# Will this change to a Trainium2 kernel pass its check?

The kernel runs 3 model parts in a row (gptneo, difft, gpt2xl) on the 8 cores of one Trainium2 chip. It is written with Tile and Bass and kept as a source tree under src/, which a build step joins into one file. The check builds it, runs it in the instruction-level simulator with the race detector on, and compares the outputs with a reference. The source before the change passes.

## The change

~~~diff
--- a/src/common/consts.py
+++ b/src/common/consts.py
@@ -4,7 +4,7 @@
 from src.common.stream import Load, landed
 from src.loads import J
 NEG = -1e30
-IDENT, MASK_D, MASK_F, SEL16, ROT, SELX, SEL6, HEADS, SEQ, COLS = 0, 128, 256, 384, 400, 496, 544, 552, 680, 728
+IDENT, MASK_D, MASK_F, SEL16, ROT, SELX, SEL6, SUM, HSEL, COLS = 0, 128, 256, 384, 400, 496, 544, 552, 808, 810
 def table():
     t = np.zeros((128, COLS), np.float32)
     i, j = np.arange(128)[:, None], np.arange(128)[None, :]
@@ -16,8 +16,9 @@
         t[48 + f, ROT + f], t[f, ROT + 48 + f] = -1, 1
         t[2 * f + 1, SELX + f] = 1
     t[:, SEL6 : SEL6 + 6] = i % 6 == np.arange(6)[None, :]
-    t[:, HEADS : HEADS + 128] = i % 2 == j // 64
-    t[:, SEQ : SEQ + 48] = i // 2 == np.arange(48)[None, :]
+    for half in range(2):
+        t[:, SUM + 128 * half : SUM + 128 * half + 128] = (i % 64 == j % 64) & (j // 64 == half)
+        t[:, HSEL + half] = np.arange(128) // 64 == half
     return t
 def loads(k):
     return [Load("cst", k.m.cst[:], k.nc.inline_tensor(table(), name="cst_table")[:, :])]
@@ -27,7 +28,7 @@
     m.sel16 = m.cb[:, SEL16 : SEL16 + 16]
     m.rot = m.cb[:96, ROT : ROT + 96]
     m.selx, m.sel6 = m.cb[:, SELX : SELX + 48], m.cb[:48, SEL6 : SEL6 + 6]
-    m.headsel, m.own_seq = m.cb[:96, HEADS : HEADS + 128], m.cb[:96, SEQ : SEQ + 48]
+    m.sumsel = [m.cb[:, SUM + 128 * half : SUM + 128 * half + 128] for half in range(2)]
 def fill(k):
     k.dve.memset(k.m.ones[:], 1.0)
     k.dve.memset(k.m.eps[:], EPS).then_inc(k.s.cst_v, 1)
@@ -36,6 +37,7 @@
     m, s, dve = k.m, k.s, k.dve
     landed(dve, k, J["cst"])
     dve.tensor_copy(out=m.ident[:], in_=m.cst[:, IDENT : IDENT + 128])
+    dve.tensor_copy(out=m.hsel[:], in_=m.cst[:, HSEL : HSEL + 2])
     dve.tensor_copy(out=m.cb[:], in_=m.cst[:]).then_inc(s.cst_v, 1)
     for eng in (k.pe, k.act, k.pool):
         eng.wait_ge(s.cst_v, 2)
--- a/src/gpt2xl/attn.py
+++ b/src/gpt2xl/attn.py
@@ -1,86 +1,108 @@
 from src.common.ctx import ACT, ALU, AX, BF16, G
 from src.common.stream import landed
-from src.gpt2xl.config import B, E, HP, S, SCALE
+from src.gpt2xl.config import B, E, H, HP, S, SCALE
 from src.gpt2xl.keys import SLOTS
 from src.loads import J
-R = 2 * B
+def heads(k, h):
+    return k.act.copy if h < 2 else k.dve.tensor_copy
 def scores(k, at, n):
     m, s, pe, dve = k.m, k.s, k.pe, k.dve
-    pe.wait_ge(s.q_v, 4)
+    dve.wait_ge(s.in_v, 6)
+    dve.memset(m.ptd[:], 0.0).then_inc(s.xa_v, 1)
+    pe.wait_ge(s.q_v, 6)
     for u in (at["keys", SLOTS - 2], at["keys", SLOTS - 1]):
         pe.wait_ge(s.gfree[u % G], u // G + 1)
+    for sp in range(2):
+        for b in range(B):
+            last = pe.matmul(k.bank[4 + sp][:, b * 8 : b * 8 + 8], m.x_k[:, b * 2 + sp, :], m.qd[:, b, :, :], start=True, stop=True)
+    last.then_inc(s.xa_pe, 1)
+    for eng in (k.act, dve):
+        eng.wait_ge(s.xa_pe, 1)
+    for h in range(H):
+        q = slice(32 * h, 32 * h + 32)
+        for sp in range(2):
+            src = k.bank[4 + sp][q, : B * 8].rearrange("p (b h u) -> p h u b", h=H, u=2)[:, h]
+            last = heads(k, h)(out=m.x_s[q, 2 * sp : 2 * sp + 2, :], in_=src)
+        if h % 2:
+            last.then_inc((s.xa_a, s.xa_v)[h // 2], 1)
+    pe.wait_ge(s.xa_v, 2)
+    pe.wait_ge(s.xa_a, 1)
+    for u in range(4):
+        pe.transpose(k.bank[6][:B, u * S : u * S + S], m.x_s[:, u, :], m.ident[:])
     for hp in range(HP):
-        for b in range(B):
-            col = (hp * B + b) * 2
-            last = pe.matmul(k.bank[4][:, col : col + 2], m.x_k[:, b * HP + hp, :], m.qd[:, hp, b, :], start=True, stop=True)
-    last.then_inc(s.xa_pe, 1)
-    dve.wait_ge(s.xa_pe, 1)
-    dve.tensor_copy(out=m.x_s[:].rearrange("s g r -> s (g r)"), in_=k.bank[4][:, : HP * R]).then_inc(s.xa_v, 1)
-    for hp in range(HP):
-        pe.matmul(k.bank[5][:R, 256 + hp : 257 + hp], m.kd[:, hp, :], m.ones[:, 0:1], start=True, stop=True)
-    pe.wait_ge(s.xa_v, 1)
-    for hp in range(HP):
-        last = pe.transpose(k.bank[5][:R, hp * S : hp * S + S], m.x_s[:, hp, :], m.ident[:])
+        last = pe.matmul(k.bank[4][:B, hp * 2 : hp * 2 + 2], m.kd[:, hp, :], m.hsel[:], start=True, stop=True)
     last.then_inc(s.xa_pe, 1)
 def softmax(k, at, n):
     m, s, act, dve = k.m, k.s, k.act, k.dve
-    past = k.bank[5][:R, : HP * S].rearrange("r (g s) -> r g s", g=HP)
-    me = k.bank[5][:R, 256 : 256 + HP]
+    past = k.bank[6][:B, :].rearrange("b (u h t) -> b h u t", u=4, h=H)
+    me = k.bank[4][:B, :H]
     dve.wait_ge(s.xa_pe, 2)
-    dve.reduce_max(out=m.x_mx[:], in_=past, axis=AX.X).then_inc(s.xa_v, 1)
-    dve.wait_ge(s.xa_v, 2)
+    dve.tensor_reduce(out=m.x_mx[:], in_=past, axis=AX.XY, op=ALU.max).then_inc(s.xa_v, 1)
+    dve.wait_ge(s.xa_v, 3)
     dve.tensor_tensor(out=m.x_m2[:], in0=m.x_mx[:], in1=me, op=ALU.max).then_inc(s.xa_v, 1)
-    dve.wait_ge(s.xa_v, 3)
+    dve.wait_ge(s.xa_v, 4)
     dve.tensor_scalar(out=m.x_nm[:], in0=m.x_m2[:], scalar1=-SCALE, scalar2=None, op0=ALU.mult).then_inc(s.xa_v, 1)
-    dve.wait_ge(s.xa_v, 4)
+    dve.wait_ge(s.xa_v, 5)
     dve.scalar_tensor_tensor(out=m.x_t[:], in0=me, scalar=SCALE, in1=m.x_nm[:], op0=ALU.mult, op1=ALU.add).then_inc(s.xa_v, 1)
     act.wait_ge(s.xa_v, 5)
-    for hp in range(HP):
-        act.activation(
-            out=m.x_p[:, hp, :], in_=past[:, hp, :], func=ACT.Exp, scale=SCALE, bias=m.x_nm[:, hp : hp + 1], accum_out=m.x_r[:, hp : hp + 1]
-        ).then_inc(s.xa_a, 1)
+    for h in range(H):
+        last = act.activation(
+            out=m.x_p[:, :, h, :], in_=past[:, h], func=ACT.Exp, scale=SCALE, bias=m.x_nm[:, h : h + 1], accum_out=m.x_r[:, h : h + 1]
+        )
+    last.then_inc(s.xa_a, 1)
+    act.wait_ge(s.xa_v, 6)
     act.activation(out=m.x_es[:], in_=m.x_t[:], func=ACT.Exp).then_inc(s.xa_a, 1)
     dve.wait_ge(s.xa_a, 3)
     dve.tensor_tensor(out=m.x_den[:], in0=m.x_r[:], in1=m.x_es[:], op=ALU.add).then_inc(s.xa_v, 1)
-    dve.wait_ge(s.xa_v, 6)
+    dve.wait_ge(s.xa_v, 7)
     dve.reciprocal(out=m.x_ri[:], in_=m.x_den[:]).then_inc(s.xa_v, 1)
-    dve.wait_ge(s.xa_v, 7)
+    dve.wait_ge(s.xa_v, 8)
+    ri = m.x_ri[:].unsqueeze(1).unsqueeze(3).to_broadcast([B, 4, H, 32])
+    dve.tensor_tensor(out=m.x_p[:], in0=m.x_p[:], in1=ri, op=ALU.mult).then_inc(s.xa_v, 1)
+    dve.tensor_tensor(out=m.x_psf[:], in0=m.x_es[:], in1=m.x_ri[:], op=ALU.mult).then_inc(s.xa_v, 1)
+    dve.wait_ge(s.xa_v, 10)
+    dve.tensor_copy(out=m.x_psx[:], in_=m.x_psf[:].unsqueeze(2).to_broadcast([B, H, E])).then_inc(s.xa_v, 1)
+def mix(k, at, n):
+    m, s, pe, act, dve = k.m, k.s, k.pe, k.act, k.dve
+    pT = k.bank[5][:].bitcast(BF16)
+    pe.wait_ge(s.xa_v, 9)
+    for u in range(4):
+        pe.transpose(pT[:, u * B : u * B + B], m.x_p[:, u].rearrange("b h t -> b (h t)"), m.identb[:B, :B])
+    pe.wait_ge(s.xa_v, 11)
     for hp in range(HP):
-        dve.tensor_scalar(out=m.x_p[:, hp, :], in0=m.x_p[:, hp, :], scalar1=m.x_ri[:, hp : hp + 1], scalar2=None, op0=ALU.mult).then_inc(s.xa_v, 1)
-    dve.tensor_tensor(out=m.x_psf[:], in0=m.x_es[:], in1=m.x_ri[:], op=ALU.mult).then_inc(s.xa_v, 1)
-def mix(k, at, n):
-    m, s, pe, dve = k.m, k.s, k.pe, k.dve
-    pe.wait_ge(s.xa_v, 10)
-    pT = k.bank[6][:].bitcast(BF16)
-    for hp in range(HP):
-        last = pe.transpose(pT[:, hp * R : hp * R + R], m.x_p[:, hp, :], m.identb[:R, :R])
+        last = pe.transpose(pT[:, (4 + hp) * B : (5 + hp) * B], m.x_psx[:, 2 * hp : 2 * hp + 2, :].rearrange("b h e -> b (h e)"), m.identb[:B, :B])
     last.then_inc(s.xa_pe, 1)
-    dve.wait_ge(s.xa_v, 10)
-    for hp in range(HP):
-        dve.tensor_scalar(out=m.dm[:, hp, :], in0=m.own_seq, scalar1=m.x_psf[:, hp : hp + 1], scalar2=None, op0=ALU.mult).then_inc(s.xa_v, 1)
-    dve.wait_ge(s.xa_pe, 3)
-    dve.tensor_copy(out=m.x_pT[:].rearrange("s g r -> s (g r)"), in_=pT[:, : HP * R]).then_inc(s.xa_v, 1)
+    for eng in (act, dve):
+        eng.wait_ge(s.xa_pe, 3)
+    for h in range(H):
+        q = slice(32 * h, 32 * h + 32)
+        last = heads(k, h)(out=m.ptd[q, :, :, h].rearrange("p b u -> p u b"), in_=pT[q, : 4 * B].rearrange("p (u b) -> p u b", u=4))
+        if h % 2:
+            last.then_inc((s.xa_a, s.xa_v)[h // 2], 1)
+    dve.wait_ge(s.xa_a, 4)
+    dve.tensor_tensor(
+        out=m.x_tv[:], in0=pT[:, 4 * B : 6 * B], in1=m.x_qkv[:, 2 * HP :, :].rearrange("p g b -> p (g b)"), op=ALU.mult
+    ).then_inc(s.xa_v, 1)
     landed(pe, k, J["x_v"])
-    pe.wait_ge(s.xa_v, 13)
-    pe.matmul(k.bank[6][:, : HP * B], m.headsel, m.dm[:].rearrange("r g b -> r (g b)"), start=True, stop=True).then_inc(s.xa_pe, 1)
-    for hp in range(HP):
-        for b in range(B):
-            col = (hp * B + b) * 2
-            last = pe.matmul(k.bank[4][:, col : col + 2], m.x_v[:, b, hp * 128 : hp * 128 + 128], m.x_pT[:, hp, 2 * b : 2 * b + 2], start=True, stop=True)
+    pe.wait_ge(s.xa_a, 4)
+    pe.wait_ge(s.xa_v, 12)
+    for b in range(B):
+        for sp in range(2):
+            rhs = m.ptd[:, b, 2 * sp : 2 * sp + 2, :]
+            last = pe.matmul(k.bank[4][:, b * 8 : b * 8 + 8], m.x_v[:, b * 2 + sp, :], rhs, start=sp == 0, stop=sp == 1)
     last.then_inc(s.xa_pe, 1)
-    dve.wait_ge(s.xa_pe, 4)
-    dve.tensor_tensor(
-        out=m.x_tv[:], in0=k.bank[6][:, : HP * B], in1=m.x_qkv[:, 2 * HP :, :].rearrange("p g b -> p (g b)"), op=ALU.mult
-    ).then_inc(s.xa_v, 1)
-    dve.wait_ge(s.xa_v, 14)
+    for half, (eng, copy, sem) in enumerate(((act, act.copy, s.xa_a), (dve, dve.tensor_copy, s.xa_v))):
+        q = slice(E * half, E * half + E)
+        eng.wait_ge(s.xa_pe, 4)
+        copy(out=m.x_x[q, :, :], in_=k.bank[4][q, : B * 8].rearrange("p (b u h) -> p u h b", u=2, h=H)[:, half]).then_inc(sem, 1)
+    pe.wait_ge(s.xa_a, 5)
+    pe.wait_ge(s.xa_v, 14)
+    for half in range(2):
+        last = pe.matmul(k.bank[6][:, : HP * B], m.sumsel[half], m.x_x[:, half::2, :], start=half == 0, stop=half == 1)
+    last.then_inc(s.xa_pe, 1)
     dve.wait_ge(s.xa_pe, 5)
-    for half in range(2):
-        part = slice(half * E, half * E + E)
-        past = k.bank[4][part, : HP * R].rearrange("p (g b h) -> p g b h", g=HP, h=2)[:, :, :, half]
-        dve.tensor_tensor(
-            out=m.x_mix[part, :, :], in0=past, in1=m.x_tv[part, :].rearrange("p (g b) -> p g b", g=HP), op=ALU.add
-        ).then_inc(s.xa_v, 1)
-    dve.wait_ge(s.xa_v, 16)
+    dve.tensor_tensor(out=m.x_mix[:].rearrange("p g b -> p (g b)"), in0=k.bank[6][:, : HP * B], in1=m.x_tv[:], op=ALU.add).then_inc(s.xa_v, 1)
+    dve.wait_ge(s.xa_v, 15)
     dve.tensor_scalar(
         out=m.x_mix[E:, HP - 1, :], in0=m.x_mix[E:, HP - 1, :], scalar1=m.x_core[E:, 6:7], scalar2=None, op0=ALU.mult
     ).then_inc(s.xa_v, 1)
--- a/src/gpt2xl/blocks.py
+++ b/src/gpt2xl/blocks.py
@@ -19,7 +19,7 @@
     exchange.scatter_rows(k, part, k.m.x_recv[:], rx, exchange.buffer(k, x)[1], A)
     return n
 def oproj(k, at, n):
-    k.pe.wait_ge(k.s.xa_v, 17)
+    k.pe.wait_ge(k.s.xa_v, 16)
     landed(k.pe, k, J["x_wo"])
     return partial(k, n, [k.m.x_mix[:, hp, :] for hp in range(HP)], [k.m.x_wo[:, hp, :] for hp in range(HP)], E["x0"], k.s.a2a_x0)
 def up(k, at, n):
@@ -28,6 +28,7 @@
     act.preload_act_table_set("gelu_apprx_tanh_and_others")
     pe.wait_ge(s.ag_g, 16)
     landed(pe, k, J["x_up"])
+    landed(pe, k, J["x_up_4"])
     pe.wait_ge(s.gfree[b], n // G)
     for c2 in range(M):
         w = 128 if c2 < M - 1 else LAST
--- a/src/gpt2xl/enter.py
+++ b/src/gpt2xl/enter.py
@@ -51,9 +51,9 @@
         dve.wait_ge(s.gfull[b], (n + half) // G + 1)
         dve.wait_ge(s.in_v, 4 + half)
         ps = k.bank[b][:P, : 8 * B].rearrange("p (c t) -> p c t", c=8)
-        dve.tensor_tensor(out=m.x_ta[:], in0=ps, in1=cols(G_A + 8 * half, 8, B), op=ALU.mult).then_inc(s.gfree[b], 1)
+        dve.tensor_tensor(out=m.x_ta[:P], in0=ps, in1=cols(G_A + 8 * half, 8, B), op=ALU.mult).then_inc(s.gfree[b], 1)
         dve.wait_ge(s.gfree[b], (n + half) // G + 1)
-        dve.tensor_tensor(out=m.x_h[:, half * 8 : half * 8 + 8, :], in0=m.x_ta[:], in1=cols(B_A + 8 * half, 8, B), op=ALU.add).then_inc(s.in_v, 1)
+        dve.tensor_tensor(out=m.x_h[:, half * 8 : half * 8 + 8, :], in0=m.x_ta[:P], in1=cols(B_A + 8 * half, 8, B), op=ALU.add).then_inc(s.in_v, 1)
     b = (n + 2) % G
     dve.wait_ge(s.gfull[b], (n + 2) // G + 1)
     dve.tensor_tensor(
--- a/src/gpt2xl/keys.py
+++ b/src/gpt2xl/keys.py
@@ -1,8 +1,8 @@
 from src.common.ctx import BF16, G
 from src.common.stream import landed
-from src.gpt2xl.config import B, HP
+from src.gpt2xl.config import B
 from src.loads import J
-SLOTS = B * HP // 8
+SLOTS = B * 2 // 8
 def turn(k, at, n, u):
     at["keys", u] = n
     m, s, pe = k.m, k.s, k.pe
--- a/src/gpt2xl/plan.py
+++ b/src/gpt2xl/plan.py
@@ -2,9 +2,8 @@
 from concourse import bass
 from src.common import arena
 from src.common.ctx import BF16, F32
-from src.common.stream import RING, Load
-from src.gpt2xl.config import A, B, C, COLS, D, E, H, HID, HP, LAST, M, P, S, STEP, VECS4
-from src.loads import J
+from src.common.stream import Load
+from src.gpt2xl.config import A, B, C, COLS, D, E, H, HID, HP, LAST, M, P, STEP, VECS4
 def core_table():
     t = np.zeros((8, 128, 8), np.float32)
     for r in range(8):
@@ -13,21 +12,23 @@
         t[r, :, A] = r == 7
     return t.reshape(8 * 128, 8)
 def matrices(k, keys, qkv, out, up, down):
-    arena.row(k, keys, ("x_k", [S, B * HP, 128], BF16))
+    arena.row(k, keys, ("x_k", [128, B * 2, 128], BF16))
     arena.row(k, qkv, ("x_wq", [P, C, COLS], BF16), ("x_wk", [P, C, COLS], BF16), ("x_wv", [P, C, COLS], BF16))
-    arena.row(k, qkv, ("x_v", [S, B, H * E], BF16))
+    arena.row(k, qkv, ("x_v", [128, B * 2, 128], BF16))
     arena.row(k, up, ("x_up", [P, C, HID], BF16))
     arena.row(k, down, ("x_dn", [128, M, D], BF16))
     return arena.row(k, out, ("x_wo", [128, HP, D], BF16), ("yrow", [80, 2048], BF16))
 def work(k, at):
+    at = arena.row(k, at, ("xo", [16, 1536], BF16))
+    arena.row(k, at, ("ptd", [128, B, 4, H], BF16))
     return arena.row(
         k, at,
-        ("x3n", [128, D], BF16), ("xo", [16, 1536], BF16), ("x_h", [P, C, B], BF16), ("x_bn", [128, 4, 6], F32), ("x_mv", [128, 2], F32),
-        ("x_ln", [128, 1], F32), ("x_rs", [128, 1], F32), ("x_ta", [P, 8, B], F32), ("x_own", [P, C, A], F32), ("x_qkv", [128, 6, B], F32),
-        ("qd", [128, HP, B, 2], BF16), ("kd", [128, HP, B * 2], F32), ("x_s", [S, HP, B * 2], F32), ("x_p", [96, HP, S], BF16),
-        ("x_pT", [S, HP, 96], BF16), ("dm", [96, HP, B], BF16), ("x_mx", [96, HP], F32), ("x_m2", [96, HP], F32), ("x_nm", [96, HP], F32),
-        ("x_r", [96, HP], F32), ("x_t", [96, HP], F32), ("x_es", [96, HP], F32), ("x_den", [96, HP], F32), ("x_ri", [96, HP], F32),
-        ("x_psf", [96, HP], F32), ("x_tv", [128, HP * B], F32), ("x_mix", [128, HP, B], BF16), ("x_h2", [P, 8, C, A], BF16),
+        ("x_ta", [128, 8, B], F32), ("x3n", [128, D], BF16), ("x_h", [P, C, B], BF16), ("x_bn", [128, 4, 6], F32), ("x_mv", [128, 2], F32),
+        ("x_ln", [128, 1], F32), ("x_rs", [128, 1], F32), ("x_own", [P, C, A], F32), ("x_qkv", [128, 6, B], F32),
+        ("qd", [128, B, H, 2], BF16), ("kd", [128, HP, B], F32), ("x_s", [128, 4, B], F32), ("x_p", [B, 4, H, 32], BF16),
+        ("x_psx", [B, H, E], BF16), ("x_x", [128, H, B], BF16), ("x_mx", [B, H], F32), ("x_m2", [B, H], F32), ("x_nm", [B, H], F32),
+        ("x_r", [B, H], F32), ("x_t", [B, H], F32), ("x_es", [B, H], F32), ("x_den", [B, H], F32), ("x_ri", [B, H], F32),
+        ("x_psf", [B, H], F32), ("x_tv", [128, HP * B], F32), ("x_mix", [128, HP, B], BF16), ("x_h2", [P, 8, C, A], BF16),
         ("x_pre", [128, M, B], F32), ("x_hid", [128, M, B], BF16), ("y2T", [P, C, A], BF16),
     )
 def small(k):
@@ -41,28 +42,23 @@
         Load("x_b_up", m.vrow4[6:VECS4, :], vec("b_up")[: HID - LAST].rearrange("(c p) -> c p", p=128)),
         Load("x_b_last", m.vrow5[:], vec("b_up")[HID - LAST :].rearrange("(c p) -> c p", c=1)),
     ]
-def past(k, name):
-    dst = k.nc.dram_tensor(f"past_{name}", [S, B, H * E], BF16)
-    setattr(k, f"past_{name}", dst)
-    src = k.ins[f"gpt2xl_{name}_past"].rearrange("b h s e -> s b h e")
-    head = lambda h: src[:, :, bass.ds(k.pid * 3 + h, 1), :].rearrange("s b h e -> s b (h e)")
-    return [Load(f"{name}{h}", dst[:, :, h * E : h * E + E], head(h)) for h in range(H)]
-def copied(k, name):
-    return [(k.s.ld[J[f"{name}{h}"] % RING], 16 * (J[f"{name}{h}"] // RING + 1)) for h in range(H)]
-def past_loads(k):
-    return [*past(k, "k"), *past(k, "v")]
+def cache(k, name, dst, gate):
+    src = k.ins[f"gpt2xl_{name}_past"][:, bass.ds(k.pid * 3, H), :, :].rearrange("b h (t u) e -> (h t) b (u e)", u=4)
+    return [Load(f"x_{name}", dst.rearrange("p (b u) e -> p b (u e)", u=2), src, gate)]
+def tall(name, dst, src, gate):
+    return [Load(name, dst[:96], src[:96], gate), Load(name + "_4", dst[96:], src[96:], gate)]
 def rows(k, name):
     return k.ins["gpt2xl_w_" + name].rearrange("(c p) n -> p c n", p=P)
 def qkv_loads(k, gate):
-    return [Load("x_w" + n, getattr(k.m, "x_w" + n)[:], rows(k, n)[:, :, bass.ds(k.pid * STEP, COLS)], gate) for n in "qkv"]
+    return [ld for n in "qkv" for ld in tall("x_w" + n, getattr(k.m, "x_w" + n)[:], rows(k, n)[:, :, bass.ds(k.pid * STEP, COLS)], gate)]
 def out_load(k, gate):
     return [Load("x_wo", k.m.x_wo[:], k.ins["gpt2xl_w_o"][bass.ds(k.pid * STEP, COLS), :].rearrange("(c p) n -> p c n", p=128), gate)]
 def key_load(k, gate):
-    return [Load("x_k", k.m.x_k[:].rearrange("s b e -> s (b e)"), k.past_k[:, :, :].rearrange("s b e -> s (b e)"), gate + copied(k, "k"))]
+    return cache(k, "k", k.m.x_k[:], gate)
 def value_load(k, gate):
-    return [Load("x_v", k.m.x_v[:].rearrange("s b e -> s (b e)"), k.past_v[:, :, :].rearrange("s b e -> s (b e)"), gate + copied(k, "v"))]
+    return cache(k, "v", k.m.x_v[:], gate)
 def up_load(k, gate):
-    return [Load("x_up", k.m.x_up[:], rows(k, "up"), gate)]
+    return tall("x_up", k.m.x_up[:], rows(k, "up"), gate)
 def down_loads(k, gate):
     down = k.ins["gpt2xl_w_down"]
     return [
--- a/src/gpt2xl/qkv.py
+++ b/src/gpt2xl/qkv.py
@@ -10,6 +10,7 @@
     pe.wait_ge(s.gfree[b], n // G)
     for part, w in enumerate((m.x_wq, m.x_wk, m.x_wv)):
         landed(pe, k, J["x_w" + "qkv"[part]])
+        landed(pe, k, J["x_w" + "qkv"[part] + "_4"])
         for hp in range(HP):
             col = (part * HP + hp) * B
             for c in range(C):
@@ -23,10 +24,9 @@
     dve.wait_ge(s.gfree[b], n // G + 1)
     dve.wait_ge(s.q_v, 1)
     for half in range(2):
-        part = slice(half * E, half * E + E)
-        dve.tensor_copy(out=m.qd[part, :, :, half], in_=m.x_qkv[part, 0:HP, :]).then_inc(s.q_v, 1)
-    dve.wait_ge(s.q_v, 3)
-    key = m.x_qkv[:, HP : 2 * HP, :].unsqueeze(3).to_broadcast([128, HP, B, 2])
-    dve.tensor_tensor(out=m.kd[:].rearrange("p g (b h) -> p g b h", h=2), in0=m.qd[:], in1=key, op=ALU.mult).then_inc(s.q_v, 1)
+        for par in range(HP):
+            dst = m.qd[half * E : half * E + E, :, par::2, half].rearrange("p b g -> p g b")
+            dve.tensor_copy(out=dst, in_=m.x_qkv[par * E : par * E + E, 0:HP, :]).then_inc(s.q_v, 1)
+    dve.tensor_tensor(out=m.kd[:], in0=m.x_qkv[:, 0:HP, :], in1=m.x_qkv[:, HP : 2 * HP, :], op=ALU.mult).then_inc(s.q_v, 1)
     return n + 1
 
--- a/src/layout.py
+++ b/src/layout.py
@@ -15,7 +15,7 @@
     k.base = (k.nc.sbuf_usable_end - k.nc.sbuf_bytes_remaining + 31) // 32 * 32
     part = arena.row(
         k, 0,
-        ("cb", [128, consts.COLS], BF16), ("ident", [128, 128], F32), ("ones", [128, 128], F32), ("eps", [128, 1], F32),
+        ("cb", [128, consts.COLS], BF16), ("ident", [128, 128], F32), ("hsel", [128, 2], F32), ("ones", [128, 128], F32), ("eps", [128, 1], F32),
         ("vc1", [128, neo.VECS], F32), ("vc2", [128, dif.VECS], F32), ("vc3", [xl.P, xl.VECS], F32), ("vc4", [128, xl.VECS4], F32), ("vc5", [xl.LAST, 1], F32),
         ("lamc", [dif.E, 4], F32), ("lamp", [dif.E, 2], F32), ("lame", [128, 2], F32), ("cutv", [128, 2], F32),
         ("x_core", [128, 8], F32), ("selown", [128, xl.A], BF16), ("x3", [128, xl.D], BF16),
--- a/src/loads.py
+++ b/src/loads.py
@@ -3,10 +3,9 @@
     "x2", "wo",
     "d_g_a", "d_g_m", "lam", "x_core", "x_g_a", "x_b_a", "x_b_o", "x_g_m", "x_b_m", "x_b_down", "x_b_q", "x_b_k", "x_b_v", "x_b_up", "x_b_last",
     "x3", "up0", "up1", "x4", "dn0", "dn1",
-    "cos0", "cos1", "sin0", "sin1", "g_h", "d_wq", "d_wk", "d_wv", "d_wo", "x_wq", "x_wk", "x_wv",
-    "k0", "k1", "k2", "k3", "v0", "v1", "v2", "v3",
+    "cos0", "cos1", "sin0", "sin1", "g_h", "d_wq", "d_wk", "d_wv", "d_wo", "x_wq", "x_wq_4", "x_wk", "x_wk_4", "x_wv", "x_wv_4",
     "d_gate", "d_up", "d_dn",
-    "x_wo", "x_k", "x_v", "x_up", "x_dn", "x_dl",
+    "x_wo", "x_k", "x_v", "x_up", "x_up_4", "x_dn", "x_dl",
 )
 J = {name: j for j, name in enumerate(ORDER)}
 
--- a/src/schedule.py
+++ b/src/schedule.py
@@ -68,7 +68,7 @@
     up, down = (lambda g, j: (ffn.up, g, j)), (lambda g, u: (ffn.down, g, u))
     n = go(
         k, at, n, (attn.scores, 4), (attn.weights, 4), (attn.mix, 4), up(0, 0), (oproj.tile, 4), (load, dplan.attention_loads, ("o", 4)),
-        (load, xplan.qkv_loads, ("o", 4)), (load, lambda k: xplan.past_loads(k)), up(0, 1), up(0, 2), (exchange.attn_fold, 1), up(0, 3),
+        (load, xplan.qkv_loads, ("o", 4)), up(0, 1), up(0, 2), (exchange.attn_fold, 1), up(0, 3),
         (exchange.attn_norm, 1, True), down(0, 0), down(0, 1), (exchange.attn_fold, 2), down(0, 2), down(0, 3), (exchange.attn_norm, 2, True),
         *(down(0, u) for u in range(4, 8)),
     )
--- a/src/sections.py
+++ b/src/sections.py
@@ -1,3 +1,4 @@
+from concourse import mybir
 from src.common import arena
 from src.common.ctx import BF16
 TOKENS = ((640, 2048), (512, 1536), (48, 1600))
@@ -15,6 +16,9 @@
         eng.nop().then_inc(s.fin, 1)
 def store(k):
     o, sp = k.outs, k.sp
+    with k.tc.manual_schedule(engines={mybir.EngineType.SP}):
+        _stores(k, o, sp)
+def _stores(k, o, sp):
     for out, src, tiles in ((o[0], k.y0s, 5), (o[1], k.y1s, 4)):
         for t in range(tiles):
             rows = out[t * 128 : t * 128 + 128, :].rearrange("(s a) d -> s a d", s=8)
~~~

## Review

The first question is how src/layout.py stacks the tiles into rows and which tiles lie beside each other in memory.

~~~text
$ cat -n src/layout.py | sed -n '1,51p'
1	from src.common import arena, consts, sems
2	from src.common.ctx import BF16, F32
3	from src.difft import config as dif
4	from src.difft import plan as dplan
5	from src.gpt2xl import config as xl
6	from src.gpt2xl import plan as xplan
7	from src.gptneo import config as neo
8	from src.gptneo import plan as nplan
9	def take(k):
10	    sems.take(k)
11	    place(k)
12	    arena.banks(k)
13	    consts.views(k)
14	def place(k):
15	    k.base = (k.nc.sbuf_usable_end - k.nc.sbuf_bytes_remaining + 31) // 32 * 32
16	    part = arena.row(
17	        k, 0,
18	        ("cb", [128, consts.COLS], BF16), ("ident", [128, 128], F32), ("ones", [128, 128], F32), ("eps", [128, 1], F32),
19	        ("vc1", [128, neo.VECS], F32), ("vc2", [128, dif.VECS], F32), ("vc3", [xl.P, xl.VECS], F32), ("vc4", [128, xl.VECS4], F32), ("vc5", [xl.LAST, 1], F32),
20	        ("lamc", [dif.E, 4], F32), ("lamp", [dif.E, 2], F32), ("lame", [128, 2], F32), ("cutv", [128, 2], F32),
21	        ("x_core", [128, 8], F32), ("selown", [128, xl.A], BF16), ("x3", [128, xl.D], BF16),
22	        ("ex_sq", [128, 512], F32), ("ex_ta", [128, 512], F32), ("ex_st", [128, 64], F32), ("ex_mm", [128, 64], F32),
23	        ("ex_var", [128, 32], F32), ("ex_ln", [128, 32], F32), ("ex_rs", [128, 32], F32), ("hown0", [128, 512], BF16), ("hown1", [128, 512], BF16),
24	        ("res", [128, neo.C, neo.T * neo.A], F32), ("y0T", [128, neo.C, neo.T * neo.A], BF16),
25	    )
26	    recv = arena.row(k, part, ("part0", [128, 2, 2048], BF16), ("part1", [128, 2, 2048], BF16))
27	    arena.row(k, part, ("cst", [128, consts.COLS], F32), ("vrow0", [32, 128], BF16))
28	    arena.row(
29	        k, recv + 16384,
30	        ("vrow1", [neo.VECS - 32, 128], BF16), ("vrow2", [dif.VECS, 128], BF16), ("lamr", [4, dif.E], BF16),
31	        ("vrow3", [xl.VECS, xl.P], BF16), ("vrow4", [xl.VECS4, 128], BF16), ("vrow5", [1, xl.LAST], BF16),
32	    )
33	    gather = arena.row(k, recv, ("recv", [128, 5, 2048], BF16))
34	    arena.row(k, recv + 1024, ("d_recv", [128, 5, dif.D], BF16))
35	    arena.row(k, recv + 16384, ("x_recv", [xl.B, xl.D], BF16))
36	    front = arena.row(
37	        k, gather, ("hT0", [128, 8, 16, 32], BF16), ("hT1", [128, 8, 16, 32], BF16), ("hT2", [128, 8, 16, 16], BF16), ("hid", [128, 8, 2, 128], BF16)
38	    )
39	    arena.row(k, gather + 12288, ("xrow", [80, 2048], BF16))
40	    arena.row(k, gather + 4096, ("d_h0", [128, 8, 12, 16], BF16))
41	    arena.row(k, gather + 8192, ("d_h1", [128, 8, 12, 32], BF16))
42	    arena.row(k, gather + 16384, ("d_h2", [128, 8, 12, 16], BF16))
43	    up = nplan.front(k, front)
44	    down, end = nplan.ffn(k, up, up + 32768)
45	    qkv = dplan.attention(k, front)
46	    first = qkv + 24576
47	    ends = [dplan.first(k, first) - up, dplan.gates(k, up) - down, dplan.work(k, down) - end]
48	    ends.append(xplan.matrices(k, front, qkv, first, up, gather) - up)
49	    ends.append(xplan.work(k, down + 12800) - end)
50	    print("layout", end, k.nc.sbuf_usable_end - k.base - end, ends)
51	    assert max(ends) <= 0
~~~

src/schedule.py is touched by the change through removal of the past loads. The question is the order of steps and the gates of loads in its first 80 lines.

~~~text
$ cat -n src/schedule.py | sed -n '1,80p'
1	from src import layout, sections
2	from src.common import consts, own, rows, stream
3	from src.common.ctx import G
4	from src.difft import attn as dattn
5	from src.difft import exchange as dex
6	from src.difft import ffn as dffn
7	from src.difft import oproj as doproj
8	from src.difft import plan as dplan
9	from src.difft import prep as dprep
10	from src.difft import qkv as dqkv
11	from src.gpt2xl import attn as xattn
12	from src.gpt2xl import blocks as xblocks
13	from src.gpt2xl import enter as xenter
14	from src.gpt2xl import exchange as xex
15	from src.gpt2xl import keys as xkeys
16	from src.gpt2xl import plan as xplan
17	from src.gpt2xl import qkv as xqkv
18	from src.gptneo import attn, exchange, ffn, norm_in, oproj, own_in, plan, qkv
19	from src.gptneo import config as neo
20	from src.loads import J
21	from src.order import E
22	def run(k):
23	    layout.take(k)
24	    with sections.section(k):
25	        at = {}
26	        n = front(k, at)
27	        n = feed(k, at, n)
28	        n = difft(k, at, n)
29	        gpt2xl(k, at, n)
30	        sections.finish(k)
31	    sections.store(k)
32	def go(k, at, n, *steps):
33	    for step, *args in steps:
34	        after = step(k, at, n, *args)
35	        n = n if after is None else after
36	    return n
37	def load(k, at, n, make, *slots):
38	    stream.issue(k, J, make(k, *([(k.s.gfull[at[j] % G], at[j] // G + 1)] for j in slots)))
39	def front(k, at):
40	    first, rest = plan.loads(k, consts.loads(k))
41	    stream.issue(k, J, first)
42	    k.pid = k.sp.partition_id()
43	    stream.issue(k, J, rest(dplan.small(k) + xplan.small(k)))
44	    k.act.preload_act_table_set(own.TABLE)
45	    consts.fill(k)
46	    n = go(k, at, 0, (norm_in.stats, 0))
47	    consts.build(k)
48	    n = go(k, at, n, (norm_in.scale, 0), (norm_in.turn, 0, 0), (norm_in.turn, 0, 1))
49	    for t in range(neo.T):
50	        steps = [
51	            (norm_in.stats, t + 1), (qkv.queries, t), (attn.scores, t - 1), (norm_in.scale, t + 1), (qkv.keys, t), (norm_in.turn, t + 1, 0),
52	            (attn.weights, t - 1), (qkv.values, t), (attn.mix, t - 1), (norm_in.turn, t + 1, 1), (oproj.tile, t - 1),
53	        ]
54	        if t == 2:
55	            for i in range(1, 7):
56	                steps.insert(2 * i, (consts.vectors, i))
57	            steps += [(consts.settle,), (dprep.cut,)]
58	        if t == 3:
59	            steps.insert(3, (own_in.load, 0))
60	            steps.insert(8, (own_in.load, 1))
61	        steps = [s for s in steps if len(s) == 1 or s[0] is consts.vectors or 0 <= s[1] < neo.T]
62	        if t == 4:
63	            steps.insert(0, (exchange.attn_fold, 0))
64	            steps.insert(5, (exchange.attn_norm, 0, False))
65	        n = go(k, at, n, *steps)
66	    return n
67	def feed(k, at, n):
68	    up, down = (lambda g, j: (ffn.up, g, j)), (lambda g, u: (ffn.down, g, u))
69	    n = go(
70	        k, at, n, (attn.scores, 4), (attn.weights, 4), (attn.mix, 4), up(0, 0), (oproj.tile, 4), (load, dplan.attention_loads, ("o", 4)),
71	        (load, xplan.qkv_loads, ("o", 4)), (load, lambda k: xplan.past_loads(k)), up(0, 1), up(0, 2), (exchange.attn_fold, 1), up(0, 3),
72	        (exchange.attn_norm, 1, True), down(0, 0), down(0, 1), (exchange.attn_fold, 2), down(0, 2), down(0, 3), (exchange.attn_norm, 2, True),
73	        *(down(0, u) for u in range(4, 8)),
74	    )
75	    n = go(
76	        k, at, n, *(up(1, j) for j in range(4)), (dex.enter_fold, 0), down(1, 0), (dex.enter_norm, 0, True), *(down(1, u) for u in range(1, 4)),
77	        (dprep.tables,), *(down(1, u) for u in range(4, 8)),
78	    )
79	    q, kk = 0, 1
80	    return go(
~~~

layout.py lines 15 to 51 stack tiles at offsets chained from k.base, and line 51 asserts max(ends) <= 0. The schedule up to line 80 shows the past loads after the load of xplan.qkv_loads. What order and gates does the rest of src/schedule.py give to loads?

~~~text
$ cat -n src/schedule.py | sed -n '79,114p'
79	    q, kk = 0, 1
80	    return go(
81	        k, at, n, (dqkv.heads, 0, q), (dqkv.heads, 0, kk), (dqkv.turn, 0, q), (dqkv.values, 0), (dqkv.turn, 0, kk), up(2, 0), (own.fetch,),
82	        (dattn.scores, 0), (dattn.weights, 0), up(2, 1), (dattn.turn, 0), up(2, 2), (own.fetch,), (dattn.mix, 0), up(2, 3),
83	        (load, dplan.gate_loads, ("up", 2)), (dattn.out, 0), down(2, 0), (doproj.tile, 0), (dex.enter_fold, 1), down(2, 1),
84	        (dex.enter_norm, 1, True), down(2, 2), down(2, 3), (load, dplan.down_load, ("dn", 2)), (load, xplan.out_load, ("do", 0)),
85	    )
86	def difft(k, at, n):
87	    q, kk = 0, 1
88	    up, down = (lambda g, c: (dffn.up, g, c)), (lambda g, u: (dffn.down, g, u))
89	    n = go(
90	        k, at, n, (dex.attn_fold, 0), (dex.attn_norm, 0, True), (dqkv.heads, 1, q), (dqkv.heads, 1, kk), (dqkv.turn, 1, q), (dex.enter_fold, 2),
91	        (dqkv.values, 1), (dqkv.turn, 1, kk), (dex.enter_norm, 2, False), (dattn.scores, 1), up(0, 0), (dattn.weights, 1), (dattn.turn, 1),
92	        (own.fetch,), (dattn.scores, 2), up(0, 1), (own.fetch,), (dattn.mix, 1), (dattn.weights, 2), up(0, 2), (dattn.out, 1), (doproj.tile, 1),
93	        (dattn.turn, 2), up(0, 3), (own.fetch,), (dattn.mix, 2), down(0, 0), down(0, 1), down(0, 2), (dattn.out, 2), (doproj.tile, 2),
94	    )
95	    n = go(
96	        k, at, n, (dqkv.heads, 2, q), (dqkv.heads, 2, kk), (dqkv.turn, 2, q), (dqkv.values, 2), (dqkv.turn, 2, kk), (dex.fold_out, 0), (xenter.send,),
97	        (dattn.scores, 3), (rows.publish, 0, k.m.y0T[:], E["d2"], k.y0s[:, :, :]), (dattn.weights, 3), (dattn.turn, 3), (dattn.mix, 3),
98	        (dex.attn_fold, 1), (dattn.out, 3), (doproj.tile, 3), (load, xplan.key_load, ("do", 3)), (dex.attn_norm, 1, False), (xenter.norm, False),
99	        (xenter.pick,), (xqkv.project,), (load, xplan.value_load, ("xq",)), (dex.attn_fold, 2), (dex.attn_norm, 2, False),
100	        *((xkeys.turn, u) for u in range(12)),
101	    )
102	    n = go(
103	        k, at, n, up(1, 0), (xattn.scores,), up(1, 1), (xattn.softmax,), up(1, 2), up(1, 3), (xattn.mix,), down(1, 0), (xblocks.oproj,),
104	        (rows.arrived, 0), down(1, 1), down(1, 2), (xex.attn_out,), *(down(1, u) for u in range(3, 6)), *(up(2, c) for c in range(4)),
105	    )
106	    end = [(k.s.gfree[at["gu", 2, 3] % G], at["gu", 2, 3] // G + 1)]
107	    return go(
108	        k, at, n, (load, lambda k: xplan.up_load(k, end)), (dex.fold_out, 1), down(2, 0), down(2, 1), down(2, 2), (load, xplan.down_loads, ("gd", 2)),
109	    )
110	def gpt2xl(k, at, n):
111	    go(
112	        k, at, n, (xblocks.up,), (dex.fold_out, 2), (rows.publish, 1, k.m.y1T[:], E["e2"], k.y1s[:, :, :]), (xblocks.down,), (rows.arrived, 1),
113	        (xex.fold_out,), (rows.publish, 2, k.m.y2T[:], E["x1"], k.y2s[:, :, :]), (rows.arrived, 2),
114	    )
~~~

The change edits src/gpt2xl/enter.py at x_ta and moves its place and shape. Which writes and waits surround x_ta, x_h and in_v in that file?

~~~text
$ cat -n src/gpt2xl/enter.py | sed -n '1,62p'
1	from src.common import exchange, own, rows
2	from src.common.ctx import ACT, ALU, G
3	from src.gpt2xl.config import A, B, B_A, B_O, C, D, G_A, P
4	from src.order import E
5	def send(k, at, n):
6	    m, s = k.m, k.s
7	    n = rows.turn(k, n, m.y1T[:, :, :16], (s.ex_v, own.DVE * (E["e0"] + 1)), m.xo)
8	    rows.complete(k.pool, k, n - 1)
9	    k.pool.remote_dma_broadcast_einops(m.x3[:, :1536], m.xo[:], s.ag_x, s.txx, repeat="R p f -> S (R p) f")
10	    return n
11	def norm(k, at, n, load):
12	    m, s, dve, act = k.m, k.s, k.dve, k.act
13	    dve.memset(m.qd[:], 0.0).then_inc(s.q_v, 1)
14	    dve.wait_ge(s.ag_x, exchange.SENDERS)
15	    dve.tensor_copy(out=m.x3[:, 1536:], in_=m.x3[:, :64]).then_inc(s.in_v, 1)
16	    for j in range(4):
17	        if j == 3:
18	            dve.wait_ge(s.in_v, 1)
19	        last = dve.bn_stats(out=m.x_bn[:, j, :], in_=m.x3[:, j * 400 : j * 400 + 400])
20	    last.then_inc(s.in_v, 1)
21	    dve.wait_ge(s.in_v, 2)
22	    dve.bn_aggr(out=m.x_mv[:], in_=m.x_bn[:]).then_inc(s.in_v, 1)
23	    if load:
24	        act.preload_act_table_set(own.TABLE)
25	    act.wait_ge(s.in_v, 3)
26	    act.activation(out=m.x_ln[:], in_=m.x_mv[:, 1:2], func=ACT.Ln, bias=m.eps[:, 0:1]).then_inc(s.in_a, 1)
27	    act.wait_ge(s.in_a, 1)
28	    act.activation(out=m.x_rs[:], in_=m.x_ln[:], func=ACT.Exp, scale=-0.5).then_inc(s.in_a, 1)
29	    dve.wait_ge(s.in_a, 2)
30	    dve.tensor_scalar(
31	        out=m.x3n[:], in0=m.x3[:], scalar1=m.x_mv[:, 0:1], scalar2=m.x_rs[:, 0:1], op0=ALU.subtract, op1=ALU.mult
32	    ).then_inc(s.in_v, 1)
33	def pick(k, at, n):
34	    m, s, pe, dve = k.m, k.s, k.pe, k.dve
35	    pe.wait_ge(s.in_v, 4)
36	    for half in range(2):
37	        b = (n + half) % G
38	        pe.wait_ge(s.gfree[b], (n + half) // G)
39	        for j in range(8):
40	            c = half * 8 + j
41	            last = pe.matmul(k.bank[b][:P, j * B : j * B + B], m.x3n[:, c * P : c * P + P], m.selx, start=True, stop=True)
42	        last.then_inc(s.gfull[b], 1)
43	    b = (n + 2) % G
44	    pe.wait_ge(s.gfree[b], (n + 2) // G)
45	    for c in range(C):
46	        last = pe.matmul(k.bank[b][:P, c * A : c * A + A], m.x3[:, c * P : c * P + P], m.selown[:], start=True, stop=True)
47	    last.then_inc(s.gfull[b], 1)
48	    cols = lambda first, n, w: m.vc3[:, first : first + n].unsqueeze(2).to_broadcast([P, n, w])
49	    for half in range(2):
50	        b = (n + half) % G
51	        dve.wait_ge(s.gfull[b], (n + half) // G + 1)
52	        dve.wait_ge(s.in_v, 4 + half)
53	        ps = k.bank[b][:P, : 8 * B].rearrange("p (c t) -> p c t", c=8)
54	        dve.tensor_tensor(out=m.x_ta[:], in0=ps, in1=cols(G_A + 8 * half, 8, B), op=ALU.mult).then_inc(s.gfree[b], 1)
55	        dve.wait_ge(s.gfree[b], (n + half) // G + 1)
56	        dve.tensor_tensor(out=m.x_h[:, half * 8 : half * 8 + 8, :], in0=m.x_ta[:], in1=cols(B_A + 8 * half, 8, B), op=ALU.add).then_inc(s.in_v, 1)
57	    b = (n + 2) % G
58	    dve.wait_ge(s.gfull[b], (n + 2) // G + 1)
59	    dve.tensor_tensor(
60	        out=m.x_own[:], in0=k.bank[b][:P, : C * A].rearrange("p (c t) -> p c t", c=C), in1=cols(B_O, C, A), op=ALU.add
61	    ).then_inc(s.gfree[b], 1)
62	    return n + 3
~~~

The hazards are work tiles moved over difft tiles (ptd shares x_ta's start), ring counts of loads, q_v and xa counts, banks 4 to 6 used earlier, and SP order. What does src/common/stream.py wait on per ring entry?

~~~text
$ cat -n src/common/stream.py | sed -n '1,14p'
1	RING = 12
2	class Load:
3	    def __init__(self, name, dst, src, gate=()):
4	        self.name, self.dst, self.src, self.gate = name, dst, src, gate
5	def issue(k, order, loads):
6	    for ld in loads:
7	        j = order[ld.name]
8	        if j >= RING:
9	            k.sp.wait_ge(k.s.ld[j % RING], 16 * (j // RING))
10	        for sem, value in ld.gate:
11	            k.sp.wait_ge(sem, value)
12	        k.sp.dma_start(out=ld.dst, in_=ld.src).then_inc(k.s.ld[j % RING], 16)
13	def landed(eng, k, j):
14	    eng.wait_ge(k.s.ld[j % RING], 16 * (j // RING + 1))
~~~

The work row starts at down+12800 by layout.py line 49, while difft work starts at down by line 47. Which difft tiles lie there, and at what offsets, according to src/difft/plan.py?

~~~text
$ cat -n src/difft/plan.py | sed -n '1,53p'
1	from src.common import arena
2	from src.common.ctx import BF16, F32
3	from src.common.stream import Load
4	from src.difft.config import C, D, E, H, M, T, V
5	def attention(k, at):
6	    return arena.row(
7	        k, at,
8	        ("d_wq", [128, C, H * E], BF16), ("d_wk", [128, C, H * E], BF16), ("d_wv", [128, C, V], BF16), ("d_wo", [E, H, D], BF16),
9	        ("cs", [E, 2, T * 128], BF16), ("d_k", [E, H, T * 128], BF16), ("d_v", [128, T, V], BF16),
10	        ("ghb", [128, V], F32), ("csr", [128, 2, T, 2, 48], BF16), ("ghr", [128, V], BF16),
11	    )
12	def first(k, at):
13	    return arena.row(
14	        k, at,
15	        ("hc_0", [128, C, 1, 128], BF16), ("d_q_0", [E, H, 128], BF16), ("qb_0", [E, 2, H, 128], BF16), ("rt1_0", [E, 256], F32), ("rt2_0", [E, 256], F32),
16	        ("d_p_0", [128, H, 128], BF16), ("d_pT_0", [128, 1, 128], BF16), ("d_sq_0", [128, V], BF16), ("d_mix_0", [128, V], BF16), ("d_mixT_0", [E, H, 128], BF16),
17	        ("d_st_0", [128, 16], F32),
18	    )
19	def gates(k, at):
20	    return arena.row(
21	        k, at,
22	        ("d_gate", [128, C, M * 128], BF16), ("d_up", [128, C, M * 128], BF16), ("sg0", [128, 256], F32), ("sg1", [128, 256], F32),
23	        ("y1T", [128, C, T * 16], BF16), ("rt1_1", [E, 512], F32), ("rt2_1", [E, 512], F32),
24	    )
25	def work(k, at):
26	    return arena.row(
27	        k, at,
28	        ("d_dn", [128, M, D], BF16), ("hc_1", [128, C, 2, 128], BF16), ("d_q_1", [E, H, T * 128], BF16), ("qb_1", [E, 2, H, 256], BF16),
29	        ("d_p_1", [128, H, 512], BF16), ("d_p_2", [128, H, 512], BF16), ("d_pT_1", [128, T, 128], BF16), ("d_sq_1", [128, V], BF16),
30	        ("d_mix_1", [128, V], BF16), ("d_mix_2", [128, V], BF16), ("d_mixT_1", [E, H, 128], BF16), ("d_mixT_2", [E, H, 128], BF16),
31	        ("d_st_1", [128, 16], F32), ("d_st_2", [128, 16], F32),
32	    )
33	def single(k, name, i):
34	    return getattr(k.m, f"{name}_{min(i, 1)}")
35	def double(k, name, i):
36	    return getattr(k.m, f"{name}_{2 - i % 2 if i else 0}")
37	def small(k):
38	    i, m = k.ins, k.m
39	    row = lambda name, at: Load("d_" + name, m.vrow2[at : at + C, :], i["difft_" + name].rearrange("(c p) -> c p", p=128))
40	    return [row("g_a", 0), row("g_m", C), Load("lam", m.lamr[:], i["difft_lam"][:, :])]
41	def matrix(k, name, p=128):
42	    return k.ins["difft_w_" + name].rearrange("(c p) n -> p c n", p=p)
43	def attention_loads(k, gate):
44	    i, m = k.ins, k.m
45	    turn = lambda name, j, half: Load(f"{name}{half}", m.csr[:, j, :, half, :], i["difft_" + name].rearrange("(t p) f -> p t f", p=128), gate)
46	    return [
47	        turn("cos", 0, 0), turn("cos", 0, 1), turn("sin", 1, 0), turn("sin", 1, 1), Load("g_h", m.ghr[:], i["difft_g_h"][:].partition_broadcast(128), gate),
48	        *(Load("d_w" + n, getattr(m, "d_w" + n)[:], matrix(k, n), gate) for n in "qkv"), Load("d_wo", m.d_wo[:], matrix(k, "o", E), gate),
49	    ]
50	def gate_loads(k, gate):
51	    return [Load("d_gate", k.m.d_gate[:], matrix(k, "mgate"), gate), Load("d_up", k.m.d_up[:], matrix(k, "mup"), gate)]
52	def down_load(k, gate):
53	    return [Load("d_dn", k.m.d_dn[:], matrix(k, "mdown"), gate)]
~~~

The sizes in the changed work row depend on names such as B, H, E, D and M, which come from src/gpt2xl/config.py. Which values does a search of src for such names show?

~~~text
$ grep -rnE '^[A-Z_0-9, ]+ = ' src
src/gptneo/config.py:2:T, D, C = 5, 2048, 16
src/gptneo/config.py:3:H, E = 2, 128
src/gptneo/config.py:4:M = 8
src/gptneo/config.py:5:A = 16
src/gptneo/config.py:6:SCALE = 0.0884
src/gptneo/config.py:7:GROUPS = ((0, 1), (2, 3), (4,))
src/gptneo/config.py:8:GROUP_OF = (0, 0, 1, 1, 2)
src/gptneo/config.py:9:SHARDS = {
src/gptneo/config.py:13:G_A, B_A, B_O, G_M, B_M, B_DOWN, B_UP, VECS = 0, 16, 32, 48, 64, 80, 96, 104
src/gptneo/plan.py:6:VECTORS = ("g_a", "b_a", "b_o", "g_m", "b_m", "b_down", "b_up")
src/gptneo/ffn.py:8:UP = M // 2
src/sections.py:3:TOKENS = ((640, 2048), (512, 1536), (48, 1600))
src/common/ctx.py:3:BF16, F32 = mybir.dt.bfloat16, mybir.dt.float32
src/common/ctx.py:4:ACT = mybir.ActivationFunctionType
src/common/ctx.py:5:ALU = mybir.AluOpType
src/common/ctx.py:6:AX = mybir.AxisListType
src/common/ctx.py:7:ALL = ("core_a", "core_b", "hbm")
src/common/ctx.py:8:CORES = 8
src/common/ctx.py:9:G = 4
src/common/ctx.py:10:EPS = 1e-05
src/common/stream.py:1:RING = 12
src/common/consts.py:6:NEG = -1e30
src/common/consts.py:7:IDENT, MASK_D, MASK_F, SEL16, ROT, SELX, SEL6, HEADS, SEQ, COLS = 0, 128, 256, 384, 400, 496, 544, 552, 680, 728
src/common/own.py:2:PE, DVE, NORM = 2, 10, 3
src/common/own.py:3:TABLE = "natural_log_exp_and_others"
src/common/exchange.py:1:SENDERS, READ = 16, 16
src/common/sems.py:3:LOCAL = (
src/common/sems.py:15:REMOTE = (
src/order.py:1:ROWS = ("o0", "o1", "o2", "d0", "d1", "p0", "d2", "e0", "p1", "p2", "x0", "e1", "e2", "x1")
src/order.py:2:E = {name: i for i, name in enumerate(ROWS)}
src/order.py:3:Q = {name: i for i, name in enumerate(r for r in ROWS if r[0] != "e" and r != "x1")}
src/difft/config.py:2:T, D, C = 4, 1536, 12
src/difft/config.py:3:H, E, V = 2, 96, 192
src/difft/config.py:4:M = 4
src/difft/config.py:5:A = 16
src/difft/config.py:6:SCALE = 0.102062073
src/difft/config.py:7:GROUPS = ((0,), (1, 2), (3,))
src/difft/config.py:8:GROUP_OF = (0, 1, 1, 2)
src/difft/config.py:9:MIX_GAIN, CUT = 0.4, 0.6
src/difft/config.py:10:SHARDS = {
(63 lines in all)
~~~

stream.py waits for load j-12 before load j; hc_1, d_q_1, qb_1 and later tiles lie over the reordered work row. Which engines last write and read those in src/difft/qkv.py?

~~~text
$ cat -n src/difft/qkv.py | sed -n '1,80p'
1	from src.common.ctx import ACT, ALU, G
2	from src.common.stream import landed
3	from src.difft.config import A, C, E, GROUPS, H, V
4	from src.difft.exchange import hT
5	from src.difft.plan import single
6	from src.loads import J
7	def span(g):
8	    return GROUPS[g][0], len(GROUPS[g]), len(GROUPS[g]) * 128
9	def heads(k, at, n, g, part):
10	    at["dh", g, part] = n
11	    m, s, pe, act = k.m, k.s, k.pe, k.act
12	    h = hT(k, g)
13	    w = span(g)[2]
14	    b, qb = n % G, single(k, "qb", g)
15	    pe.wait_ge(getattr(s, f"ag_i{g}"), 16)
16	    if g == 0:
17	        landed(pe, k, J[("d_wq", "d_wk")[part]])
18	    pe.wait_ge(s.gfree[b], n // G)
19	    for hh in range(H):
20	        out = k.bank[b][:E, hh * w : hh * w + w].rearrange("p (r t) -> p r t", r=8)
21	        for c in range(C):
22	            last = pe.matmul(out, (m.d_wq, m.d_wk)[part][:, c, hh * E : hh * E + E], h[:, :, c, :], start=c == 0, stop=c == C - 1)
23	    last.then_inc(s.gfull[b], 1)
24	    act.wait_ge(s.rt_v, 4 * g)
25	    act.wait_ge(s.gfull[b], n // G + 1)
26	    for hh in range(H):
27	        last = act.activation(
28	            out=qb[:, part, hh, :w].rearrange("p (t r a) -> p r t a", r=8, a=A),
29	            in_=k.bank[b][:E, hh * w : hh * w + w].rearrange("p (r t a) -> p r t a", r=8, a=A), func=ACT.Copy,
30	        )
31	    last.then_inc(s.gfree[b], 1)
32	    return n + 1
33	def values(k, at, n, g):
34	    at["dv", g] = n
35	    m, s, pe, dve, pool = k.m, k.s, k.pe, k.dve, k.pool
36	    h = hT(k, g)
37	    t0, nt, _ = span(g)
38	    b, hc = n % G, single(k, "hc", g)
39	    pool.wait_ge(getattr(s, f"ag_i{g}"), 16)
40	    if g:
41	        v_1 = at["dv", g - 1]
42	        pool.wait_ge(s.gfull[v_1 % G], v_1 // G + 1)
43	    for i in range(nt):
44	        pool.tensor_copy(
45	            out=hc[:, :, i, :].rearrange("p c (r a) -> p c r a", r=8), in_=h[:, :, :, i * A : i * A + A].rearrange("p r c a -> p c r a")
46	        ).then_inc(s.hc, 1)
47	    if g == 0:
48	        landed(pe, k, J["d_wv"])
49	    pe.wait_ge(s.gfree[b], n // G)
50	    for i in range(nt):
51	        pe.wait_ge(s.hc, t0 + i + 1)
52	        for c in range(C):
53	            last = pe.matmul(k.bank[b][:, i * V : i * V + V], hc[:, c, i, :], m.d_wv[:, c, :], start=c == 0, stop=c == C - 1)
54	    last.then_inc(s.gfull[b], 1)
55	    dve.wait_ge(s.gfull[b], n // G + 1)
56	    dve.tensor_copy(out=m.d_v[:, t0 : t0 + nt, :].rearrange("p t e -> p (t e)"), in_=k.bank[b][:, : nt * V]).then_inc(s.gfree[b], 1)
57	    return n + 1
58	def turn(k, at, n, g, part):
59	    m, s, pe, dve = k.m, k.s, k.pe, k.dve
60	    nh = at["dh", g, part]
61	    t0, _, w = span(g)
62	    tok = slice(t0 * 128, t0 * 128 + w)
63	    b, r = nh % G, n % G
64	    count = 4 * g + 2 * part
65	    x = single(k, "qb", g)[:, part, :, :w]
66	    out = (single(k, "d_q", g), m.d_k)[part][:, :, tok]
67	    pe.wait_ge(s.gfree[b], nh // G + 1)
68	    pe.wait_ge(s.gfree[r], n // G)
69	    swapped = k.bank[r][:E, : H * w].rearrange("p (h t) -> p h t", h=H)
70	    pe.matmul(swapped, m.rot, x, start=True, stop=True).then_inc(s.gfull[r], 1)
71	    over_h = lambda f: m.cs[:, f, tok].unsqueeze(1).to_broadcast([E, H, w])
72	    t1, t2 = (y[:, : H * w].rearrange("p (h t) -> p h t", h=H) for y in (single(k, "rt1", g), single(k, "rt2", g)))
73	    if count == 0:
74	        dve.wait_ge(s.tab_v, 2)
75	    dve.wait_ge(s.gfree[b], nh // G + 1)
76	    dve.wait_ge(s.rt_v, count)
77	    dve.tensor_tensor(out=t1, in0=x, in1=over_h(0), op=ALU.mult).then_inc(s.rt_v, 1)
78	    dve.wait_ge(s.gfull[r], n // G + 1)
79	    dve.tensor_tensor(out=t2, in0=swapped, in1=over_h(1), op=ALU.mult).then_inc(s.gfree[r], 1)
80	    dve.wait_ge(s.rt_v, count + 1)
~~~

Banks 4 to 6, used earlier, were named as a hazard. Which banks does src/difft/attn.py use, and which engine reads them last?

~~~text
$ cat -n src/difft/attn.py | sed -n '1,80p'
1	from src.common.ctx import ACT, ALU, AX, BF16, G
2	from src.difft.config import E, GROUP_OF, H, SCALE, V
3	from src.difft.plan import double, single
4	SMALL = {"mx": (0, 2), "nm": (2, 4), "rs": (4, 6), "ri": (6, 8), "co": (8, 10), "ss": (10, 11), "ln": (11, 12), "rstd": (12, 13)}
5	def stats(k, i):
6	    t = double(k, "d_st", i)
7	    return lambda name: t[:, SMALL[name][0] : SMALL[name][1]]
8	def scores(k, at, n, i):
9	    m, s, pe, act, dve = k.m, k.s, k.pe, k.act, k.dve
10	    w = (i + 1) * 128
11	    p, st, q, q0 = double(k, "d_p", i), stats(k, i), single(k, "d_q", i), i * 128 if i else 0
12	    pe.wait_ge(s.rt_v, 4 * (GROUP_OF[i] + 1))
13	    pe.wait_ge(s.ds_x, 2 * i)
14	    for hh in range(H):
15	        out = k.bank[4 + hh]
16	        pe.matmul(out[:, :w], q[:, hh, q0 : q0 + 128], m.d_k[:, hh, :w], start=True, stop=False)
17	        pe.matmul(out[:, w - 128 : w], m.identb[:], m.maskd[:], start=False, stop=True).then_inc(s.ds_pe, 1)
18	    for hh in range(H):
19	        dve.wait_ge(s.ds_pe, 2 * i + 1 + hh)
20	        dve.reduce_max(out=st("mx")[:, hh : hh + 1], in_=k.bank[4 + hh][:, :w], axis=AX.X).then_inc(s.ds_v, 1)
21	    dve.wait_ge(s.ds_v, 3 * i + 2)
22	    dve.tensor_scalar(out=st("nm"), in0=st("mx"), scalar1=-SCALE, scalar2=None, op0=ALU.mult).then_inc(s.ds_v, 1)
23	    act.wait_ge(s.ds_v, 3 * i + 3)
24	    if i >= 2:
25	        act.wait_ge(s.dw_pe, i - 1)
26	    for hh in range(H):
27	        act.activation(
28	            out=p[:, hh, :w], in_=k.bank[4 + hh][:, :w], func=ACT.Exp, scale=SCALE, bias=st("nm")[:, hh : hh + 1], accum_out=st("rs")[:, hh : hh + 1]
29	        ).then_inc(s.ds_x, 1)
30	def weights(k, at, n, i):
31	    m, s, dve = k.m, k.s, k.dve
32	    w = (i + 1) * 128
33	    p, st = double(k, "d_p", i), stats(k, i)
34	    dve.wait_ge(s.ds_x, 2 * i + 2)
35	    dve.reciprocal(out=st("ri"), in_=st("rs")).then_inc(s.ds_w, 1)
36	    dve.wait_ge(s.ds_w, 4 * i + 1)
37	    dve.tensor_tensor(out=st("co"), in0=st("ri"), in1=m.cutv[:], op=ALU.mult).then_inc(s.ds_w, 1)
38	    dve.wait_ge(s.ds_w, 4 * i + 2)
39	    dve.tensor_scalar(out=p[:, 0, :w], in0=p[:, 0, :w], scalar1=st("co")[:, 0:1], scalar2=None, op0=ALU.mult).then_inc(s.ds_w, 1)
40	    dve.wait_ge(s.ds_w, 4 * i + 3)
41	    dve.scalar_tensor_tensor(out=p[:, 1, :w], in0=p[:, 1, :w], scalar=st("co")[:, 1:2], in1=p[:, 0, :w], op0=ALU.mult, op1=ALU.add).then_inc(s.ds_w, 1)
42	def turn(k, at, n, i):
43	    m, s, pe, dve = k.m, k.s, k.pe, k.dve
44	    p, dst = double(k, "d_p", i), single(k, "d_pT", i)
45	    pT = k.bank[6][:].bitcast(BF16)
46	    pe.wait_ge(s.ds_w, 4 * i + 4)
47	    pe.wait_ge(s.dw_v, i)
48	    for j in range(i + 1):
49	        last = pe.transpose(pT[:, j * 128 : j * 128 + 128], p[:, 1, j * 128 : j * 128 + 128], m.identb[:])
50	    last.then_inc(s.dw_pe, 1)
51	    dve.wait_ge(s.dw_pe, i + 1)
52	    if i:
53	        mix_1 = at["dm", i - 1]
54	        dve.wait_ge(s.gfull[mix_1 % G], mix_1 // G + 1)
55	    dve.tensor_copy(out=dst[:, : i + 1, :].rearrange("p j q -> p (j q)"), in_=pT[:, : (i + 1) * 128]).then_inc(s.dw_v, 1)
56	def mix(k, at, n, i):
57	    at["dm", i] = n
58	    nv = at["dv", GROUP_OF[i]]
59	    m, s, pe, act, dve = k.m, k.s, k.pe, k.act, k.dve
60	    b = n % G
61	    src, st = single(k, "d_pT", i), stats(k, i)
62	    pe.wait_ge(s.dw_v, i + 1)
63	    pe.wait_ge(s.gfree[nv % G], nv // G + 1)
64	    pe.wait_ge(s.gfree[b], n // G)
65	    out = k.bank[b][:, :V]
66	    for j in range(i + 1):
67	        last = pe.matmul(out, src[:, j, :], m.d_v[:, j, :], start=j == 0, stop=j == i)
68	    last.then_inc(s.gfull[b], 1)
69	    act.wait_ge(s.gfull[b], n // G + 1)
70	    act.wait_ge(s.dm_a, 3 * i)
71	    act.activation(out=single(k, "d_sq", i)[:], in_=out, func=ACT.Square, accum_out=st("ss")).then_inc(s.dm_a, 1)
72	    act.wait_ge(s.dm_a, 3 * i + 1)
73	    act.activation(out=st("ln"), in_=st("ss"), func=ACT.Ln, scale=1.0 / V, bias=m.eps[:, 0:1]).then_inc(s.dm_a, 1)
74	    act.wait_ge(s.dm_a, 3 * i + 2)
75	    if i:
76	        mix_1 = at["dm", i - 1]
77	        act.wait_ge(s.gfree[mix_1 % G], mix_1 // G + 1)
78	    act.activation(out=st("rstd"), in_=st("ln"), func=ACT.Exp, scale=-0.5).then_inc(s.dm_a, 1)
79	    dve.wait_ge(s.dm_a, 3 * i + 3)
80	    dve.scalar_tensor_tensor(
~~~

difft/attn.py and difft/qkv.py show the engines of banks 4 to 6, hc, d_q, qb and d_p. Which tiles does src/gptneo/plan.py place in front and ffn, so that the slack can be computed?

~~~text
$ cat -n src/gptneo/plan.py | sed -n '1,37p'
1	from concourse import bass
2	from src.common import arena
3	from src.common.ctx import BF16, F32
4	from src.common.stream import Load
5	from src.gptneo.config import A, C, D, E, H, M, T, VECS
6	VECTORS = ("g_a", "b_a", "b_o", "g_m", "b_m", "b_down", "b_up")
7	def front(k, at):
8	    return arena.row(
9	        k, at,
10	        ("xin0", [128, D], BF16), ("xin1", [128, D], BF16), ("xn", [128, D], BF16),
11	        ("h1_0", [128, C, 128], BF16), ("h1_1", [128, C, 128], BF16),
12	        ("q0", [128, H, 128], BF16), ("q1", [128, H, 128], BF16), ("kT", [128, H, T * 128], BF16), ("v", [128, T, H * E], BF16),
13	        ("p", [128, H, 384], BF16), ("pT", [128, H, 3, 128], BF16), ("mix0", [128, H, 128], BF16), ("mix1", [128, H, 128], BF16),
14	        ("bn", [128, 4, 6], F32), ("mv", [128, 2], F32), ("lnv", [128, 1], F32), ("rstd", [128, 1], F32),
15	        ("mx", [128, H], F32), ("nm", [128, H], F32), ("rs", [128, H], F32), ("ri", [128, H], F32),
16	        ("wq", [128, C, H * E], BF16), ("wk", [128, C, H * E], BF16), ("wv", [128, C, H * E], BF16), ("wo", [128, H, D], BF16),
17	    )
18	def ffn(k, up, down):
19	    return arena.row(k, up, ("up", [128, C, M * 128], BF16)), arena.row(k, down, ("dn", [128, M, D], BF16))
20	def loads(k, consts):
21	    i, m = k.ins, k.m
22	    w = lambda name: i["gptneo_" + name].rearrange("(c p) n -> p c n", p=128)
23	    x = i["gptneo_x"]
24	    xt = lambda t, gate=(): Load(f"x{t}", (m.xin0, m.xin1)[t % 2][:], x[t * 128 : t * 128 + 128, :], gate)
25	    read = lambda t: [(k.s.ln_v, 3 * t + 3)]
26	    at = lambda j: m.vrow0[j * C : j * C + C, :] if j < 2 else m.vrow1[(j - 2) * C : min(j * C + C, VECS) - 2 * C, :]
27	    vec = {v: Load(v, at(j), i["gptneo_" + v].rearrange("(c p) -> c p", p=128)) for j, v in enumerate(VECTORS)}
28	    up = [Load(f"up{h}", m.up[:, 8 * h : 8 * h + 8, :], w("w_up")[:, 8 * h : 8 * h + 8, :]) for h in range(2)]
29	    first = [
30	        xt(0), *consts, vec["g_a"], vec["b_a"], Load("wq", m.wq[:], w("w_q")), xt(1), Load("wk", m.wk[:], w("w_k")), Load("wv", m.wv[:], w("w_v"))
31	    ]
32	    rest = lambda small: [
33	        *(Load(f"own{t}", m.xrow[t * A : t * A + A, :], x[bass.ds(k.pid * A + t * 128, A), :]) for t in range(T)),
34	        *(vec[v] for v in VECTORS[2:]), xt(2, read(0)), Load("wo", m.wo[:], w("w_o")), *small, xt(3, read(1)), *up, xt(4, read(2)),
35	        *(Load(f"dn{h}", m.dn[:, 4 * h : 4 * h + 4, :], w("w_down")[:, 4 * h : 4 * h + 4, :]) for h in range(2)),
36	    ]
37	    return first, rest
~~~

neo ffn gives end = down + 32768, so the new work row, counted from xo to y2T, fits. The store in sections.py now sits in a manual schedule on SP, outside the critical section; what do the Tile pages in docs/ say of manual_schedule?

~~~text
$ grep -rnE 'manual_schedule|matmul.*(free (shape|size|dim)|element count|same shape)|accum_out.*(all|every|free)' docs
(library or docs, not printed)
~~~

docs/trainium-docs/programming-models/02-tile.md line 184 says that for the engines given in engines= (all of them if it is left out) the region keeps the order as written, adds no wait of its own and leaves Tile to add those that the data calls for. Acceptance of flat matmul outputs with a two-axis right side, and of AX.XY, stays open. Memory, waits, ring positions and banks worked out cleanly on the lines that were read, apart from the xl config values. Does the changed kernel pass the check?

## Verdict

1. The change loads the caches directly, packs four positions per partition, reorders and reshapes the tiles of the work row and recounts semaphores.
2. Memory: difft/plan.py puts hc_1 at 12288 to 18432 from down. xo at 12800, x_ta and ptd at 15872 and x3n at 17408 follow the PE reads of values 2; x3n also follows scores 3. The memset of ptd waits for in_v 6, after the last x_ta read. Given M = 7, the row ends at 32320, below 32768 (gptneo/plan.py line 19).
3. Counts: q_v reaches 1 + 4 + 1 = 6; xa_v reaches 16, which oproj now awaits; xa_a passes 1, 3, 4, 5 in order.
4. Banks 4, 5 and 6: difft scores 3 and turn 3 are read before PE proceeds (ds_w 16, dw_v 4). The copies that ACT and DVE then share out by head or half read different quadrants.
5. Ring: ORDER matches the issue order, and stream.py line 9 waits for load j-12, so no increments mix. x_k keeps its ("do", 3) gate; both halves of each split load are awaited.
6. Order: stores on SP come after the section, in written order; PE, ACT and DVE take the steps in one order, so no cycle shows.
7. Open: acceptance of flat matmul outputs against two-axis operands and of AX.XY, unseen; acceptance is likelier. The head and position algebra agrees, so a pass weighs most.

Forecast: passes.

## The check

~~~text
tile_stack_gptneo_difft_gpt2xl.py: 40 modules, 1715 lines
Relative error of output 0 in the simulator: 4.188e-03
Relative error of output 1 in the simulator: 6.013e-03
Relative error of output 2 in the simulator: 7.322e-03
1 passed
~~~

## What the pass rests on

The changed kernel passed with relative errors of 4.188e-03, 6.013e-03 and 7.322e-03, so flat matmul outputs and AX.XY were accepted. The probability tile ptd is now filled by ACT and DVE together. Is the wait of PE for xa_a 4 in mix the sole order between the ACT half of ptd and the value matmuls?

In mix of src/gpt2xl/attn.py, ACT copies heads 0 and 1 into ptd and DVE copies heads 2 and 3. PE waits for xa_v 12, which covers the DVE half and the memset, and for xa_a 4, which covers the ACT half. DVE itself waits for xa_a 4 after its increment to 12, so xa_v 12 carries no order from the ACT copies into ptd. Without the PE wait, the value matmuls read partitions 0 to 63 of ptd with nothing ordering them after the ACT copies, which should be a data race.

~~~diff
--- a/src/gpt2xl/attn.py
+++ b/src/gpt2xl/attn.py
@@ -84,7 +84,6 @@
         out=m.x_tv[:], in0=pT[:, 4 * B : 6 * B], in1=m.x_qkv[:, 2 * HP :, :].rearrange("p g b -> p (g b)"), op=ALU.mult
     ).then_inc(s.xa_v, 1)
     landed(pe, k, J["x_v"])
-    pe.wait_ge(s.xa_a, 4)
     pe.wait_ge(s.xa_v, 12)
     for b in range(B):
         for sp in range(2):
~~~

The build should succeed and the run should stop with the race detector's RaceCondition on ptd, likely between an ACT copy in mix that writes it and a PE value matmul that reads it.

~~~text
tile_stack_gptneo_difft_gpt2xl.py: 40 modules, 1714 lines
E   concourse.bass_interp.WorkerRaceCondition: Worker process crashed during simulation: 1 (exit code 1), 2 (exit code 1), 3 (exit code 1), 4 (exit code 1), 5 (exit code 1), 6 (exit code 1), 7 (exit code 1), 8 (exit code 1)
E   Worker 1 raised bass_rust.RaceCondition: Single-core race (core 0)
E   READ(timed_kernel/ptd_222) without proper synchronization with prior op WRITE(timed_kernel/ptd_222) which is Activation instruction #216, but this READ is only synchronized with Activation instructions through #215.
E   Prior Instruction I-4123 : ACT TensorCopy wait:S[xa_pe]>=3 out=[dt.bfloat16@timed_kernel/ptd_222_set:[[768, 32], [4, 4], [16, 48]]] in=[dt.bfloat16@bank5_set:[[1024, 32], [1, 192]]]  layer=timed_kernel
E   Current Instruction I-4131 :  PE Matmult wait:S[xa_v]>=12 out=[dt.float32@bank4_set:[[512, 128], [1, 8]]] in=[dt.bfloat16@timed_kernel/ptd_222_set:[[768, 128], [1, 8]], dt.bfloat16@timed_kernel/x_v_216_set:[[12288, 128], [1, 128]]] start_tensor_calc=True stop_tensor_calc=False tile_size=(128, 128) tile_position=(0, 0)  layer=timed_kernel
E   Prior WRITE AP: PhysicalAccessPattern(ap=[[768, 32], [4, 4], [16, 48]], offset=0, dtype=dt.bfloat16, dynamic_ap_info=None, memref='timed_kernel/ptd_222', memsetref='timed_kernel/ptd_222_set', shape_register=None, bass_ap=None)
E   Current READ AP: PhysicalAccessPattern(ap=[[768, 128], [1, 8]], offset=0, dtype=dt.bfloat16, dynamic_ap_info=None, memref='timed_kernel/ptd_222', memsetref='timed_kernel/ptd_222_set', shape_register=None, bass_ap=None)
E   Shadow view of prior WRITE:1989
E   Shadow view of current READ:1996
E   Prior Instruction Traceback:
E     File "test_sim_stack_gptneo_difft_gpt2xl.py", line 1161, in test_tile_stack_gptneo_difft_gpt2xl
E       _rtest()
E     File "test_sim_stack_gptneo_difft_gpt2xl.py", line 867, in test_tile_stack_gptneo_difft_gpt2xl
E       _ret = tile_stack_gptneo_difft_gpt2xl_kernel(tc, ins, outs)
E     File "src/main.py:9, in tile_stack_gptneo_difft_gpt2xl_kernel
E       schedule__run(common_ctx__Ctx(tc, ins, outs))
E     File "src/schedule.py:28, in schedule__run
E       n = schedule__difft(k, at, n)
E     File "src/schedule.py:102, in schedule__difft
E       n = schedule__go(
E     File "src/schedule.py:34, in schedule__go
E       after = step(k, at, n, *args)
E     File "src/gpt2xl/attn.py:79, in gpt2xl_attn__mix
E       last = gpt2xl_attn__heads(k, h)(out=m.ptd[q, :, :, h].rearrange("p b u -> p u b"), in_=pT[q, : 4 * gpt2xl_config__B].rearrange("p (u b) -> p u b", u=4))
E   Current Instruction Traceback:
E     File "test_sim_stack_gptneo_difft_gpt2xl.py", line 1161, in test_tile_stack_gptneo_difft_gpt2xl
E       _rtest()
E     File "test_sim_stack_gptneo_difft_gpt2xl.py", line 867, in test_tile_stack_gptneo_difft_gpt2xl
E       _ret = tile_stack_gptneo_difft_gpt2xl_kernel(tc, ins, outs)
E     File "src/main.py:9, in tile_stack_gptneo_difft_gpt2xl_kernel
E       schedule__run(common_ctx__Ctx(tc, ins, outs))
E     File "src/schedule.py:28, in schedule__run
E       n = schedule__difft(k, at, n)
E     File "src/schedule.py:102, in schedule__difft
E       n = schedule__go(
E     File "src/schedule.py:34, in schedule__go
E       after = step(k, at, n, *args)
E     File "src/gpt2xl/attn.py:91, in gpt2xl_attn__mix
E       last = pe.matmul(k.bank[4][:, b * 8 : b * 8 + 8], m.x_v[:, b * 2 + sp, :], rhs, start=sp == 0, stop=sp == 1)
E   caused by RuntimeError: in instruction I-4131: OpDebugInfo(OpDebugInfoData { op_name: None, tensorizer_id: None, filename: Some("tile_stack_gptneo_difft_gpt2xl.py"), lineno: Some(1103), bass_funcname: Some("gpt2xl_attn__mix"), kernel_name: Some("test_tile_stack_gptneo_difft_gpt2xl:timed_kernel"), 
E   (The other workers' errors are in this exception's `raised`, and on stderr.)
1 failed
~~~

## Why

In mix of src/gpt2xl/attn.py, the changed kernel fills ptd from two engines: ACT copies heads 0 and 1, DVE heads 2 and 3. Before the value matmuls, PE waits for xa_a 4, which ACT raises after its copies, and for xa_v 12, which DVE raises after its own. With both waits the check passed. With only the xa_a wait removed, RaceCondition named a PE matmul, waiting for xa_v 12, as a read of ptd unordered with an ACT copy. The runs do not isolate the reordered work row, the load ring, the bank reuse or the other counts. In mix, each tile that the value matmuls read had a PE wait covering every engine or load that filled it, and removing the wait for ACT's share of ptd left an ACT write unordered although the wait for DVE's stayed.

Read before the verdict: src/layout.py:1-51, src/schedule.py:1-80, src/schedule.py:79-114, src/gpt2xl/enter.py:1-62, src/common/stream.py:1-14, src/difft/plan.py:1-53, src/difft/qkv.py:1-80, src/difft/attn.py:1-80, src/gptneo/plan.py:1-37.
